# Will this change to a Trainium2 kernel pass its check?

The kernel runs 3 model parts in a row (unet, rnnt, qwen05) on the 8 cores of one Trainium2 chip. It is written with Tile and Bass and kept as a source tree under src/, which a build step joins into one file. The check builds it, runs it in the instruction-level simulator with the race detector on, and compares the outputs with a reference. The source before the change passes.

## The change

~~~diff
--- a/src/common/arena.py
+++ b/src/common/arena.py
@@ -3,7 +3,7 @@
 BYTES = {F32: 4, BF16: 2}
 BANK = 512
 KB = 1024
-SIZE = 207 * KB
+SIZE = 207 * KB + 512
 REGIONS = {
     "consts": (0, 1.75),
     "tables": (1.75, 12.5),
@@ -21,6 +21,7 @@
     "rnnt slots": (141.5, 151.75),
     "unet slots": (151.75, 161.75),
     "qwen weights 0": (162, 205),
+    "angles": (205, 207.5),
     "qwen slots": (162, 190),
 }
 class Arena:
--- a/src/common/groupnorm.py
+++ b/src/common/groupnorm.py
@@ -4,7 +4,7 @@
 def stats(k, s, parts, t):
     for i, part in enumerate(parts):
         s.dve.up(k.nc.vector.bn_stats(out=t.stats[:, i, :], in_=part))
-def run(k, s, parts, outs, t, gain, bias, func, pair, fill, pending=None):
+def run(k, s, parts, outs, t, gain, bias, func, bank, pending=None):
     nc, v, w, dve = k.nc, k.nc.vector, t.w, s.dve
     def then(inst):
         dve.wait(dve, dve.up(inst))
@@ -14,11 +14,8 @@
         then(v.tensor_add(w[:, 0:1], w[:, 0:1], pending))
     n = dve.up(v.scalar_tensor_tensor(out=w[:, 1:2], in0=w[:, 0:1], scalar=w[:, 0:1], in1=w[:, 1:2], op0=ALU.mult, op1=ALU.add))
     s.pe.wait(dve, n)
-    ps = pair[0:80, 1, 0:2]
+    ps = k.arena.banks(bank)[0:80, 0:2]
     dve.wait(s.pe, s.pe.up(nc.tensor.matmul(ps, lhsT=k.c.groups[:], rhs=w[:, 0:2], start=True, stop=True)))
-    for _ in range(fill[1]):
-        mm = nc.tensor.matmul(pair[:, 0, 0 : fill[0].shape[1]], lhsT=k.c.ident[:], rhs=fill[0], start=True, stop=True)
-    s.pe.up(mm)
     then(v.tensor_tensor(out=w[:, 2:4], in0=ps, in1=k.c.zero_eps[:], op=ALU.add))
     n = dve.up(v.scalar_tensor_tensor(out=w[:, 6:7], in0=w[:, 2:3], scalar=w[:, 2:3], in1=w[:, 3:4], op0=ALU.mult, op1=ALU.subtract, reverse1=True))
     s.pool.wait(dve, n)
--- a/src/qwen05/plan.py
+++ b/src/qwen05/plan.py
@@ -38,9 +38,10 @@
         self.gains = put("q_gains", [cf.ROWS, 4, cf.C], BF16)
         self.bv = put("q_bv", [128, 2, 128], BF16)
         self.rows, self.cols = put("q_rows", [4, 128], BF16), put("q_cols", [128, 4], F32)
-        put = k.arena.region("qwen work")
+        put = k.arena.region("angles")
         self.angles = [put(f"q_angle{i}", [128, 4, 32], BF16) for i in range(2)]
         self.angles4 = [put(f"q_angle4{i}", [128, 4, 4, 32], BF16) for i in range(2)]
+        put = k.arena.region("qwen work")
         self.p = [put(f"q_p{i}", [128, 512], BF16) for i in range(2)]
         self.pt = [put(f"q_pt{i}", [128, 512], BF16) for i in range(2)]
         self.sg = [put(f"q_sg{i}", [128, cf.HALF], F32) for i in range(2)]
--- a/src/schedule.py
+++ b/src/schedule.py
@@ -21,7 +21,7 @@
             qwen_tables.fixed(k, q)
         elif stage == "conv2":
             send(unet_load.third(k, u) + qwen_load.vectors(k, q))
-        elif stage == "norm3":
+        elif stage == "heads":
             qwen_tables.loaded(k, q)
         elif stage == "project":
             send(rnnt_load.first(k, r) + rnnt_load.second(k, r))
--- a/src/unet/config.py
+++ b/src/unet/config.py
@@ -6,6 +6,6 @@
 HEAD = 64
 LAST = 512
 MINE = 96
-FILL = (22, 32, 16)
+FILL = (18, 26, 20)
 GAINS = ("g_r1", "b_r1", "b_c1c", "time", "g_r2", "b_r2", "b_c2c", "g_at", "b_at", "b_o")
 
--- a/src/unet/layer.py
+++ b/src/unet/layer.py
@@ -15,10 +15,10 @@
     during("conv2")
     norms.third(k, p, pairs[1])
     k.table("Exp")
-    during("norm3")
     project.run(k, p)
     during("project")
     heads.run(k, p)
+    during("heads")
     leave.run(k, p)
     leave.send(k, p)
 
--- a/src/unet/norms.py
+++ b/src/unet/norms.py
@@ -10,28 +10,33 @@
 def banks(pair):
     return [pair[0:80, b, 0 : cf.HALF] for b in range(2)]
 def fill(k, p, n):
-    return k.arena.pairs[3], (p.xs[:].rearrange("p n c -> p (n c)"), cf.FILL[n])
+    bank = k.arena.banks(6)
+    with order.section(k, pe=[p.xs, k.c.ident, k.arena.pairs[3]]) as s:
+        for _ in range(cf.FILL[n]):
+            mm = k.nc.tensor.matmul(bank[:, 0:480], lhsT=k.c.ident[:], rhs=p.xs[:].rearrange("p n c -> p (n c)"), start=True, stop=True)
+        s.pe.up(mm)
 def send(k, p, n):
     for t, out in enumerate(p.every[n % 2]):
         k.x.gather(out[:], p.h[t :: cf.KT, :], "R p t -> S (R p) t")
+    fill(k, p, n)
 def open_section(k, p, source, turned=()):
-    small = [*p.norm, k.arena.pairs[3], k.c.groups, k.c.zero_eps, k.c.ident, p.xs]
+    small = [*p.norm, k.arena.pairs[3], k.c.groups, k.c.zero_eps]
     return order.section(k, pe=[*small, *turned], dve=[*small, *source], pool=[p.w, k.c.neg_half], act=[p.w, *source])
 def first(k, p):
     pair = k.arena.pairs[0]
     ps = turn.view(pair[:, 0, :], 80, cf.T)
-    with open_section(k, p, [pair, p.pend], [p.rows]) as s:
+    with open_section(k, p, [pair, p.pend], [p.rows, k.c.ident]) as s:
         groupnorm.stats(k, s, halves(ps), p)
         s.dve.wait(s.dve, columns.to_columns(k, s, p.cols[:], p.rows[:], 7))
         s.dve.up(k.nc.vector.tensor_add(p.pend[:], p.col["b_c1c"], p.col["time"]))
-        groupnorm.run(k, s, halves(ps), halves(p.h), p, p.col["g_r1"], p.col["b_r1"], ACTF.Silu, *fill(k, p, 0))
+        groupnorm.run(k, s, halves(ps), halves(p.h), p, p.col["g_r1"], p.col["b_r1"], ACTF.Silu, 7)
     send(k, p, 0)
     with order.section(k, dve=[pair, p.x]) as s:
         s.dve.up(k.nc.vector.tensor_copy(p.x[:], ps))
 def second(k, p, pair):
     with open_section(k, p, [pair, p.pend]) as s:
         groupnorm.stats(k, s, banks(pair), p)
-        groupnorm.run(k, s, banks(pair), halves(p.h), p, p.col["g_r2"], p.col["b_r2"], ACTF.Silu, *fill(k, p, 1), pending=p.pend[:])
+        groupnorm.run(k, s, banks(pair), halves(p.h), p, p.col["g_r2"], p.col["b_r2"], ACTF.Silu, 7, pending=p.pend[:])
     send(k, p, 1)
 def third(k, p, pair):
     with open_section(k, p, [p.x, pair, p.res]) as s:
@@ -39,7 +44,7 @@
             s.dve.up(k.nc.vector.scalar_tensor_tensor(out=part, in0=conv, scalar=p.col["b_c2c"], in1=part, op0=ALU.add, op1=ALU.add))
         s.dve.own()
         groupnorm.stats(k, s, halves(p.x), p)
-        groupnorm.run(k, s, halves(p.x), halves(p.h), p, p.col["g_at"], p.col["b_at"], ACTF.Identity, *fill(k, p, 2))
+        groupnorm.run(k, s, halves(p.x), halves(p.h), p, p.col["g_at"], p.col["b_at"], ACTF.Identity, 7)
         s.act.up(k.nc.scalar.activation(
             out=p.res[:].rearrange("c r (n s) -> c n r s", s=16), in_=p.x[:].rearrange("c (n r s) -> c n r s", n=6, s=16),
             func=ACTF.Identity, bias=p.col["b_o"], scale=1.0))
~~~

## Review

The change moves the q_angle tiles to a new region, moves qwen_tables.loaded to a later stage and pulls the PE fill out of groupnorm. What do the arena regions and the placement code in src/common/arena.py look like?

~~~text
$ cat -n src/common/arena.py | sed -n '1,80p'
1	from concourse import mybir
2	F32, BF16 = mybir.dt.float32, mybir.dt.bfloat16
3	BYTES = {F32: 4, BF16: 2}
4	BANK = 512
5	KB = 1024
6	SIZE = 207 * KB
7	REGIONS = {
8	    "consts": (0, 1.75),
9	    "tables": (1.75, 12.5),
10	    "unet weights": (12.5, 27.5),
11	    "rnnt rows": (12.5, 15.25),
12	    "qwen first": (15.25, 22.5),
13	    "rnnt weights": (27.5, 109),
14	    "unet gathers": (54, 62),
15	    "unet convs": (62, 67),
16	    "qwen weights 1": (27.5, 70.5),
17	    "qwen work": (70.75, 141.5),
18	    "unet work": (109, 145.5),
19	    "rnnt work": (109, 141.5),
20	    "rnnt vectors": (145.5, 151.5),
21	    "rnnt slots": (141.5, 151.75),
22	    "unet slots": (151.75, 161.75),
23	    "qwen weights 0": (162, 205),
24	    "qwen slots": (162, 190),
25	}
26	class Arena:
27	    def __init__(self, tc):
28	        self.nc = tc.nc
29	        self.slab = self.nc.alloc_sbuf_tensor("arena", [128, SIZE], mybir.dt.uint8)
30	        self.base = self.nc.sbuf_base - SIZE
31	        self.pairs = [self.nc.alloc_psum_tensor(f"banks{i}", [128, 2, BANK], F32) for i in range(4)]
32	    def banks(self, n):
33	        return self.pairs[n // 2][:, n % 2, :]
34	    def region(self, name):
35	        return Region(self, *(int(kb * KB) for kb in REGIONS[name]))
36	class Region:
37	    def __init__(self, arena, at, end):
38	        self.arena, self.at, self.end = arena, at, end
39	    def __call__(self, name, shape, dtype):
40	        size = BYTES[dtype]
41	        for n in shape[1:]:
42	            size *= n
43	        at, self.at = self.at, self.at + -(-size // 32) * 32
44	        assert at % 32 == 0 and self.at <= self.end, (name, self.at / KB, self.end / KB)
45	        return self.arena.nc.alloc_sbuf_tensor_at(name, list(shape), dtype, offset=self.arena.base + at)
~~~

arena.py gives SIZE as 207 KB before the change; angles would sit at 205 to 207.5, and the slab is one allocation. Hazards so far: SBUF capacity, shifted qwen work tiles over other regions, angles4 written later than before. Which tiles does plan.py place after the moved ones, and with what sizes?

~~~text
$ cat -n src/qwen05/plan.py | sed -n '1,80p'
1	from src.common.arena import BF16, F32
2	from src.qwen05 import config as cf
3	class Weights:
4	    def __init__(self, k, i):
5	        put = k.arena.region(f"qwen weights {i}")
6	        self.layer = i
7	        self.q, self.k, self.v = (put(f"q{i}_w{n}", [128, 7, 128], BF16) for n in "qkv")
8	        self.o = put(f"q{i}_wo", [128, 7, cf.C], BF16)
9	        self.gate, self.up = put(f"q{i}_wg", [128, 7, cf.HID], BF16), put(f"q{i}_wu", [128, 7, cf.HID], BF16)
10	        self.down = put(f"q{i}_wd", [128, 5, cf.C], BF16)
11	class Half:
12	    def __init__(self, put, first, slots, g):
13	        self.g, self.tiles = g, (2 * g, 2 * g + 1)
14	        name = lambda n: f"q{'ab'[g]}_{n}"
15	        self.x, self.h = put(name("x"), [cf.ROWS, cf.C], F32), put(name("h"), [cf.ROWS, cf.C], BF16)
16	        self.sq, self.norm = put(name("sq"), [cf.ROWS, cf.C], BF16), put(name("norm"), [cf.ROWS, 8], F32)
17	        self.hrows = [first(name(f"hrows{t}"), [128, cf.C], BF16) for t in range(2)]
18	        self.ht = put(name("ht"), [128, 7, cf.HALF], BF16)
19	        self.raw = [put(name(f"raw{i}"), [128, cf.HALF], BF16) for i in range(2)]
20	        self.t1 = [put(name(f"t1{i}"), [128, cf.HALF], BF16) for i in range(2)]
21	        self.t2 = [put(name(f"t2{i}"), [128, cf.HALF], BF16) for i in range(2)]
22	        self.q, self.k = put(name("q"), [128, cf.HALF], BF16), put(name("k"), [128, cf.HALF], BF16)
23	        self.v = put(name("v"), [128, 2, 128], BF16)
24	        self.soft = put(name("soft"), [128, 4, 4], F32)
25	        self.mix = [put(name(f"mix{t}"), [128, 128], BF16) for t in range(2)]
26	        self.mixes, self.mixt = put(name("mixes"), [cf.ROWS, 8, 128], BF16), put(name("mixt"), [128, 7, cf.ROWS], BF16)
27	        self.hid = put(name("hid"), [128, 5, cf.HALF], BF16)
28	        self.part = [put(name(f"part{t}"), [128, cf.C], BF16) for t in range(2)]
29	        self.parts = [put(name(f"parts{t}"), [128, cf.C], BF16) for t in range(2)]
30	        self.slots = slots(name("slots"), [cf.ROWS, 8, cf.C], BF16)
31	        self.shared = [*self.hrows, self.mixes, *self.parts, self.slots]
32	class Plan:
33	    def __init__(self, k):
34	        put = k.arena.region("tables")
35	        self.mask, self.perm = put("q_mask", [128, 128], BF16), put("q_perm", [128, 128], BF16)
36	        self.same, self.fold = put("q_same", [128, 16], F32), put("q_fold", [128, 2, cf.ROWS], BF16)
37	        self.cos, self.sin = put("q_cos", [128, cf.T], BF16), put("q_sin", [128, cf.T], BF16)
38	        self.gains = put("q_gains", [cf.ROWS, 4, cf.C], BF16)
39	        self.bv = put("q_bv", [128, 2, 128], BF16)
40	        self.rows, self.cols = put("q_rows", [4, 128], BF16), put("q_cols", [128, 4], F32)
41	        put = k.arena.region("qwen work")
42	        self.angles = [put(f"q_angle{i}", [128, 4, 32], BF16) for i in range(2)]
43	        self.angles4 = [put(f"q_angle4{i}", [128, 4, 4, 32], BF16) for i in range(2)]
44	        self.p = [put(f"q_p{i}", [128, 512], BF16) for i in range(2)]
45	        self.pt = [put(f"q_pt{i}", [128, 512], BF16) for i in range(2)]
46	        self.sg = [put(f"q_sg{i}", [128, cf.HALF], F32) for i in range(2)]
47	        first, slots = k.arena.region("qwen first"), k.arena.region("qwen slots")
48	        self.halves = [Half(put, first, slots, g) for g in range(2)]
49	        self.shared = [t for h in self.halves for t in h.shared]
~~~

In what order does src/schedule.py emit the stages?

~~~text
$ cat -n src/schedule.py | sed -n '1,70p'
1	from src.common.kernel import Kernel
2	from src.qwen05 import layer as qwen_layer
3	from src.qwen05 import load as qwen_load
4	from src.qwen05 import plan as qwen_plan
5	from src.qwen05 import tables as qwen_tables
6	from src.rnnt import layer as rnnt_layer
7	from src.rnnt import load as rnnt_load
8	from src.rnnt import plan as rnnt_plan
9	from src.unet import layer as unet_layer
10	from src.unet import load as unet_load
11	from src.unet import plan as unet_plan
12	MOVES = 49
13	def run(tc, ins, outs):
14	    k = Kernel(tc, ins, outs)
15	    u, r, q = unet_plan.Plan(k), rnnt_plan.Plan(k), qwen_plan.Plan(k)
16	    w = [qwen_plan.Weights(k, i) for i in range(2)]
17	    send = k.stream.send
18	    def in_unet(stage):
19	        if stage == "conv1":
20	            send(unet_load.second(k, u))
21	            qwen_tables.fixed(k, q)
22	        elif stage == "conv2":
23	            send(unet_load.third(k, u) + qwen_load.vectors(k, q))
24	        elif stage == "norm3":
25	            qwen_tables.loaded(k, q)
26	        elif stage == "project":
27	            send(rnnt_load.first(k, r) + rnnt_load.second(k, r))
28	    def in_qwen(i, stage):
29	        if i == 0 and stage == "columns":
30	            rnnt_layer.send(k, r)
31	        elif i == 0 and stage == "first":
32	            send(qwen_load.attention(k, w[1], 1))
33	            k.store(1, r.slots, range(4))
34	        elif i == 0 and stage == "second":
35	            send(qwen_load.mlp(k, w[1], 1)[:1])
36	        elif i == 0 and stage == "third":
37	            send(qwen_load.mlp(k, w[1], 1)[1:])
38	    with tc.manual_schedule(), k.x.open(u.shared + r.shared + q.shared, MOVES):
39	        send(unet_load.first(k, u))
40	        k.table("Silu")
41	        unet_layer.run(k, u, in_unet)
42	        send(rnnt_load.third(k, r))
43	        k.table("Sigmoid")
44	        rnnt_layer.steps(k, r, u.y, u.yrows)
45	        k.table("Exp")
46	        send(qwen_load.attention(k, w[0], 0) + qwen_load.mlp(k, w[0], 0))
47	        k.store(0, u.slots, range(6))
48	        rnnt_layer.mlp(k, r, q.halves)
49	        qwen_layer.run(k, q, w, in_qwen)
50	        for h in q.halves:
51	            k.store(2, h.slots, h.tiles)
~~~

schedule.py shows rnnt loads sent at project, ahead of the new place of loaded. Which tiles does qwen_tables.loaded read and write?

~~~text
$ cat -n src/qwen05/tables.py | sed -n '1,70p'
1	from concourse import mybir
2	from src.common import columns
3	from src.common import order
4	from src.common.arena import BF16
5	from src.qwen05 import config as cf
6	ALU = mybir.AluOpType
7	def fixed(k, p):
8	    g = k.nc.gpsimd
9	    with order.section(k, pool=[p.mask, p.perm, p.fold, k.c.ident, k.c.ident32, p.same]) as s:
10	        s.pool.up(g.memset(p.mask[:], 0.0))
11	        for b in range(4):
12	            s.pool.up(g.tensor_copy(p.perm[:, b * 32 : b * 32 + 32], k.c.ident[:, (b ^ 1) * 32 : (b ^ 1) * 32 + 32]))
13	        s.pool.up(g.memset(p.fold[:], 0.0))
14	        s.pool.up(g.tensor_copy(p.same[:], k.c.ident32[:, 0:16]))
15	        s.pool.own()
16	        for r in range(1, 8):
17	            s.pool.up(g.tensor_tensor(out=p.same[:], in0=p.same[:], in1=k.c.ident32[:, 16 * r : 16 * r + 16], op=ALU.add))
18	            s.pool.own()
19	        s.pool.up(g.affine_select(out=p.mask[:], in_=p.mask[:], pattern=[[-1, 128]], compare_op=ALU.is_ge, fill=cf.MASKED, base=0, channel_multiplier=1))
20	        for i in range(2):
21	            s.pool.up(g.tensor_copy(p.fold[:, i, 16 * i : 16 * i + 16], p.same[:]))
22	def loaded(k, p):
23	    nc, v, pairs = k.nc, k.nc.vector, k.arena.pairs
24	    dve = [p.cols, *p.angles, *p.angles4, p.cos, p.sin, *pairs[2:]]
25	    with order.section(k, pe=[p.rows, k.c.ident, *p.angles4, *pairs[2:]], dve=dve) as s:
26	        s.dve.wait(s.dve, columns.to_columns(k, s, p.cols[:], p.rows[:], 7))
27	        for i in (0, 2):
28	            s.dve.up(v.tensor_scalar_mul(p.cols[:, i : i + 1], p.cols[:, i : i + 1], 0.125))
29	        for n, (src, wide, out, signs) in enumerate(((p.angles[0], p.angles4[0], p.cos, (1, 1)), (p.angles[1], p.angles4[1], p.sin, (-1, 1)))):
30	            for b in range(4):
31	                count = s.dve.up(v.tensor_scalar_mul(wide[:, :, b, :], src[:], float(signs[b % 2])))
32	            s.pe.wait(s.dve, count)
33	            ps = k.arena.banks(5 + n).bitcast(BF16)
34	            for i in range(4):
35	                mm = nc.tensor.transpose(ps[:, i * 128 : i * 128 + 128], wide[:, i, :, :].rearrange("p b c -> p (b c)"), k.c.ident[:])
36	            s.dve.wait(s.pe, s.pe.up(mm))
37	            s.dve.up(v.tensor_copy(out[:], ps[:, 0:512]))
~~~

The sections carry the waits between engines. How does order.section record reads and writes of tiles and emit waits?

~~~text
$ cat -n src/common/order.py | sed -n '1,80p'
1	from contextlib import contextmanager
2	class Line:
3	    def __init__(self, tc, engine, name):
4	        self.engine, self.sem, self.n = engine, tc.alloc_semaphore(name), 0
5	    def up(self, inst):
6	        inst.then_inc(self.sem, 1)
7	        self.n += 1
8	        return self.n
9	    def wait(self, other, n):
10	        if n > 0:
11	            self.engine.wait_ge(other.sem, n)
12	    def own(self):
13	        self.wait(self, self.n)
14	class Lines:
15	    def __init__(self, tc):
16	        nc = tc.nc
17	        self.pe, self.act, self.dve = Line(tc, nc.tensor, "pe"), Line(tc, nc.scalar, "act"), Line(tc, nc.vector, "dve")
18	        self.pool = Line(tc, nc.gpsimd, "pool")
19	        self.early = []
20	    def finished(self, line, n, *tensors):
21	        self.early.append((line, n, tensors))
22	@contextmanager
23	def section(k, **uses):
24	    done, lines = {}, k.lines
25	    lines.early = []
26	    for name in uses:
27	        getattr(lines, name).n = 0
28	    with k.tc.tile_critical(done=done):
29	        yield lines
30	        for line, n, tensors in [(getattr(lines, e), getattr(lines, e).n, t) for e, t in uses.items()] + lines.early:
31	            done.setdefault((line.sem, n), []).extend(t[:] for t in tensors)
~~~

order.py resets the line counts in each section and hands pairs of semaphore and count to tile_critical. The capacity of SBUF is not yet shown by any line. Which lines of docs give the usable bytes of a partition?

~~~text
$ grep -rnE '20[78](\.[0-9]+)? ?K|192 ?K|2129|2119|SBUF (size|capacity)|per partition|reserved' docs
(library or docs, not printed)
~~~

docs memories/01-sbuf.md gives about 207.87 KiB usable, above 207.5. The section code names pairs and banks as plain tensors. Which lines of src/ use the PSUM pairs, the banks or the xs tile?

~~~text
$ grep -rnE 'pairs|banks\(|\bxs\b|p\.norm|self\.norm' src
src/qwen05/down.py:5:    nc, ps = k.nc, k.arena.pairs[2 + i]
src/qwen05/tables.py:23:    nc, v, pairs = k.nc, k.nc.vector, k.arena.pairs
src/qwen05/tables.py:24:    dve = [p.cols, *p.angles, *p.angles4, p.cos, p.sin, *pairs[2:]]
src/qwen05/tables.py:25:    with order.section(k, pe=[p.rows, k.c.ident, *p.angles4, *pairs[2:]], dve=dve) as s:
src/qwen05/tables.py:33:            ps = k.arena.banks(5 + n).bitcast(BF16)
src/qwen05/project.py:7:    nc, v, pairs, at = k.nc, k.nc.vector, k.arena.pairs, slice(h.g * cf.HALF, (h.g + 1) * cf.HALF)
src/qwen05/project.py:8:    qk, swapped, rows = pairs[3], pairs[2], pairs[1]
src/qwen05/plan.py:16:        self.sq, self.norm = put(name("sq"), [cf.ROWS, cf.C], BF16), put(name("norm"), [cf.ROWS, 8], F32)
src/qwen05/mixed.py:7:    nc, bank, turned, pair, n = k.nc, k.arena.pairs[2][:, 0, :], k.arena.pairs[2], k.arena.pairs[1], cf.ROWS
src/qwen05/columns.py:6:    nc, pairs = k.nc, (k.arena.pairs[0], k.arena.pairs[3])
src/qwen05/columns.py:7:    with order.section(k, pe=[*h.hrows, k.c.ident, *pairs], act=[h.ht, *pairs], dve=[h.ht, *pairs]) as s:
src/qwen05/columns.py:8:        for i, pair in enumerate(pairs):
src/qwen05/fold.py:5:    nc, pair = k.nc, k.arena.pairs[1]
src/qwen05/up.py:8:    pairs = [k.arena.pairs[(tiles.start + m) % 4] for m in range(len(hts))]
src/qwen05/up.py:9:    with order.section(k, pe=[w.gate, w.up, h.ht, *pairs], act=[*pairs, *p.sg], dve=[*pairs, *p.sg, h.hid]) as s:
src/qwen05/up.py:11:            ps, sg, at = pairs[m], p.sg[m % 2], tiles.start + m
src/qwen05/heads.py:15:    pairs = k.arena.pairs
src/qwen05/heads.py:17:    pe = [h.q, *known, p.mask, k.c.ident, *p.p, *p.pt, *pairs]
src/qwen05/heads.py:18:    with norm.section(k, other, pe, [*pairs[:3], h.soft, *p.p, *p.pt], [*pairs, h.soft, *p.pt]) as s:
src/common/arena.py:31:        self.pairs = [self.nc.alloc_psum_tensor(f"banks{i}", [128, 2, BANK], F32) for i in range(4)]
src/common/arena.py:32:    def banks(self, n):
src/common/arena.py:33:        return self.pairs[n // 2][:, n % 2, :]
src/common/columns.py:4:    ps = k.arena.banks(bank)
src/common/attend.py:15:    nc, pairs, banks = k.nc, k.arena.pairs, k.arena.banks
src/common/attend.py:21:            it, ps, rows = items[n], pairs[n % 2], items[n].q.shape[1]
src/common/attend.py:42:            it, ps, rows = items[n], banks(4 + n % 2).bitcast(BF16), items[n].q.shape[1]
src/common/attend.py:47:            turned[n] = s.pe.up(turn.blocks(k, banks(4 + n % 2), [p[n % 2][0:rows, r * 128 : r * 128 + 128] for r in range(tiles)], rows))
src/common/attend.py:56:            ps, w = banks(6 + n % 2)[0:rows, 0:64], soft[0:rows, n, :]
src/rnnt/drive.py:7:    v, pairs = k.nc.vector, k.arena.pairs
src/rnnt/drive.py:8:    with order.section(k, pe=[p.w_in, x, *pairs[:2]], dve=[p.drive, p.cols, p.xb, xrows, p.bias, *pairs[:2]]) as s:
src/rnnt/drive.py:11:            ps, n = k.arena.banks(b), m1 - m0
src/rnnt/down.py:5:    nc, pair, xs = k.nc, k.arena.pairs[0], [h.x for h in halves]
src/rnnt/down.py:6:    with order.section(k, pe=[p.w_down, p.hid, pair], dve=[pair, p.xb, p.yrows, *xs], act=[*xs, p.yrows]) as s:
src/rnnt/down.py:14:        for x, at in zip(xs, (0, 32)):
src/rnnt/first.py:6:    nc, pairs, banks = k.nc, k.arena.pairs, k.arena.banks
src/rnnt/first.py:7:    with order.section(k, pe=[p.rows, *p.hc, k.c.ident, *pairs[2:]], dve=[p.cols, p.state0, p.cell, *pairs[2:]]) as s:
src/rnnt/first.py:10:            s.dve.wait(s.pe, s.pe.up(turn.blocks(k, banks(bank), [rows[:, m * 128 : m * 128 + 128] for m in range(cf.KT)], cf.SEQ)))
src/rnnt/first.py:11:            s.dve.up(nc.vector.tensor_copy(out[:], turn.view(banks(bank), 128, cf.KT * cf.SEQ)))
src/rnnt/lstm.py:9:            k.arena.banks(bank)[:, 0 : (m1 - m0) * 16], lhsT=k.c.ident32[:], rhs=p.drive[:, i, m0:m1, :].rearrange("p m s -> p (m s)"), start=True, stop=False)
src/rnnt/lstm.py:12:    ps = k.arena.banks(bank)
(92 lines in all)
~~~

norms now have a fill section on pe alone. Where do the docs say how a critical section with done clears or reuses semaphores?

~~~text
$ grep -rnE 'tile_critical.*done|done=|done\b.*semaphore|semaphore.*\bdone\b' docs/trainium-docs/programming-models
(library or docs, not printed)
~~~

The grep pointed to docs 02-tile.md lines 118 to 160. Does Tile order the entry of a section against earlier waits on the same semaphores?

~~~text
$ cat -n docs/trainium-docs/programming-models/02-tile.md | sed -n '116,180p'
(library or docs, not printed)
~~~

02-tile.md says Tile orders aliases at the edges of a section, not within one, and an increment waits for the previous count, which closes the fill counts. The shift of 2560 bytes moves each half's x; src/rnnt/down.py names both xs and w_down. Where does the rnnt plan place w_down, hid, xb and yrows?

~~~text
$ cat -n src/rnnt/plan.py | sed -n '1,32p'
1	from src.common.arena import BF16, F32
2	from src.rnnt.config import VECTORS
3	COUNT = sum(n for _, n in VECTORS)
4	class Plan:
5	    def __init__(self, k):
6	        put = k.arena.region("rnnt weights")
7	        self.w_in, self.w_back = put("r_win", [128, 5, 2560], BF16), put("r_wback", [128, 5, 2560], BF16)
8	        self.w_o = put("r_wo", [128, 5, 640], BF16)
9	        self.w_up, self.w_down = put("r_wup", [128, 5, 1280], BF16), put("r_wdown", [128, 10, 640], BF16)
10	        put = k.arena.region("rnnt vectors")
11	        self.rows, self.cols = put("r_rows", [COUNT, 128], BF16), put("r_cols", [128, COUNT], F32)
12	        self.bias = put("r_bias", [64, 2, 640], BF16)
13	        self.hc = [put("r_h0", [16, 640], BF16), put("r_c0", [16, 640], BF16)]
14	        put = k.arena.region("rnnt rows")
15	        self.yrows, self.yout = put("r_yrows", [64, 640], BF16), put("r_yout", [64, 640], BF16)
16	        put = k.arena.region("rnnt work")
17	        self.state0, self.cell = put("r_state0", [128, 80], BF16), put("r_cell", [128, 80], F32)
18	        self.drive = put("r_drive", [128, 4, 20, 16], F32)
19	        self.sig, self.sigo = put("r_sig", [128, 160], F32), put("r_sigo", [128, 80], F32)
20	        self.cand, self.out = put("r_cand", [128, 80], F32), put("r_out", [128, 80], F32)
21	        self.fc, self.ig = put("r_fc", [128, 80], F32), put("r_ig", [128, 80], F32)
22	        self.trail = put("r_trail", [128, 5, 64], BF16)
23	        self.xb, self.x1 = put("r_xb", [64, 2, 320], F32), put("r_x1", [64, 2, 320], F32)
24	        self.stats, self.mv, self.w = put("r_stats", [64, 2, 6], F32), put("r_mv", [64, 2], F32), put("r_w", [64, 4], F32)
25	        self.hn, self.h = put("r_hn", [64, 640], BF16), put("r_h", [128, 5, 64], BF16)
26	        self.hid = put("r_hid", [128, 10, 64], BF16)
27	        self.slots = k.arena.region("rnnt slots")("r_slots", [64, 8, 640], BF16)
28	        self.shared = [self.slots]
29	        at, self.col = 0, {}
30	        for name, n in VECTORS:
31	            self.col[name] = self.cols[:, at : at + n]
32	            at += n
~~~

In what order does src/rnnt/down.py read w_down on PE and write the x tiles of the halves?

~~~text
$ cat -n src/rnnt/down.py | sed -n '1,20p'
1	from src.common import matmul
2	from src.common import order
3	from src.rnnt import config as cf
4	def run(k, p, halves):
5	    nc, pair, xs = k.nc, k.arena.pairs[0], [h.x for h in halves]
6	    with order.section(k, pe=[p.w_down, p.hid, pair], dve=[pair, p.xb, p.yrows, *xs], act=[*xs, p.yrows]) as s:
7	        outs = [pair[0 : cf.ROWS, b, 0 : cf.HALF] for b in range(2)]
8	        done = [s.pe.up(mm) for mm in matmul.wide(k, outs, p.w_down, p.hid, cf.UP, cf.HALF)]
9	        for b in range(2):
10	            s.dve.wait(s.pe, done[b])
11	            n = s.dve.up(nc.vector.tensor_add(p.yrows[:, b * cf.HALF : (b + 1) * cf.HALF], outs[b], p.xb[:, b, :]))
12	        s.act.wait(s.dve, n)
13	        s.dve.wait(s.dve, n)
14	        for x, at in zip(xs, (0, 32)):
15	            s.dve.up(nc.vector.tensor_copy(x[:, 0:640], p.yrows[at : at + 32, :]))
16	            s.act.up(nc.scalar.copy(x[:, 640:896], p.yrows[at : at + 32, 0:256]))
17	def send(k, p):
18	    with order.section(k, dve=[p.yrows, p.yout]) as s:
19	        s.dve.up(k.nc.vector.tensor_copy(p.yout[:], p.yrows[:]))
20	    k.x.gather(p.slots[:], p.yout[:], "R t c -> S t R c")
~~~

down.py waits for both PE counts before it writes x. What values have the constants in the config files, which set the tile sizes?

~~~text
$ grep -rnE '^[A-Z_, ]+ = ' src
src/qwen05/norm.py:5:ALU, ACTF = mybir.AluOpType, mybir.ActivationFunctionType
src/qwen05/config.py:1:T = 512
src/qwen05/config.py:2:C = 896
src/qwen05/config.py:3:KT = 7
src/qwen05/config.py:4:HALF = 256
src/qwen05/config.py:5:ROWS = 32
src/qwen05/config.py:6:WIDE = 448
src/qwen05/config.py:7:HEAD = 64
src/qwen05/config.py:8:HEADS = 7
src/qwen05/config.py:9:HID = 608
src/qwen05/config.py:10:HT = ((0, 128), (128, 128), (256, 128), (384, 128), (512, 96))
src/qwen05/config.py:11:EPS = 1e-6
src/qwen05/config.py:12:MASKED = -(2.0**100)
src/qwen05/layer.py:10:FIRST, LAST = slice(0, 3), slice(3, 5)
src/qwen05/tables.py:6:ALU = mybir.AluOpType
src/qwen05/project.py:5:ALU, ACTF = mybir.AluOpType, mybir.ActivationFunctionType
src/qwen05/columns.py:4:SPLIT = ((0, 4), (4, 7))
src/qwen05/up.py:5:ACTF = mybir.ActivationFunctionType
src/qwen05/load.py:3:TILES = "(k p) c -> p k c"
src/schedule.py:12:MOVES = 49
src/common/arena.py:3:BYTES = {F32: 4, BF16: 2}
src/common/arena.py:4:BANK = 512
src/common/arena.py:5:KB = 1024
src/common/arena.py:6:SIZE = 207 * KB
src/common/arena.py:7:REGIONS = {
src/common/stream.py:2:RING = 12
src/common/consts.py:3:ALU = mybir.AluOpType
src/common/consts.py:4:EPS = 1e-6
src/common/exchange.py:2:GROUPS = [list(range(8))]
src/common/groupnorm.py:3:ALU = mybir.AluOpType
src/common/attend.py:6:ALU, ACTF, AX = mybir.AluOpType, mybir.ActivationFunctionType, mybir.AxisListType
src/rnnt/drive.py:5:ALU = mybir.AluOpType
src/rnnt/config.py:1:C = 640
src/rnnt/config.py:2:HALF = 320
src/rnnt/config.py:3:KT = 5
src/rnnt/config.py:4:SEQ = 16
src/rnnt/config.py:5:STEPS = 4
src/rnnt/config.py:6:ROWS = SEQ * STEPS
src/rnnt/config.py:7:GATES = 20
src/rnnt/config.py:8:GROUPS = ((0, 10), (10, 15), (15, 20))
(70 lines in all)
~~~

x of half b lies at 106784 to 110368 and w_down at 98560 to 111360; that overlap is ordered inside the section of down.py. For the moved mixes and parts the argument rests on data flow, likely sound; src/qwen05/layer.py was not read. Does the changed kernel pass?

## Verdict

1. The change moves the angle tiles to 205-207.5 KB, shifts the other qwen work tiles down 2560 bytes, runs loaded after heads, and makes the PE fill a section after each send.
2. Memory: two angles of 256 bytes and two angles4 of 1024 fill 2560 bytes exactly. SIZE is 212480; docs 01-sbuf.md gives about 207.87 KiB usable. No region of arena.py overlaps 205-207.5, so rnnt loads sent earlier cannot overwrite angles.
3. Shift: x of half b lies at 106784-110368, over w_down (98560-111360). down.py lines 9-16 wait for both PE counts before x is written. Tile orders aliases at section edges.
4. Remote writes: the moved mixes and parts lie over rnnt weights, rnnt work and old unet work. Another core's write likely follows the hrows exchange, which follows down on this core; layer.py was not read, so this stays partly open.
5. Fill: pe lists xs, ident and pairs[3]; the statistics stay in bank 7 and fill in bank 6. Line 157 of 02-tile.md makes increments wait for the previous section's count, so the pe count is safe. The DVE waits on pe in groupnorm come before the fill.
6. loaded: vectors are sent at conv2, before it; its pairs are listed. No cycle was found.
7. The greatest risk is step 4; it likely comes out ordered.

Forecast: passes.

## The check

~~~text
tile_stack_unet_rnnt_qwen05.py: 49 modules, 1260 lines
Relative error of output 0 in the simulator: 2.677e-03
Relative error of output 1 in the simulator: 3.647e-03
Relative error of output 2 in the simulator: 4.148e-03
1 passed
~~~

## What the pass rests on

The changed kernel passed with errors of 2.677e-03, 3.647e-03 and 4.148e-03, which does not show why. The new place of loaded lies behind the rnnt sends, so the separate region for angles carries that move. What does the check report when the region lies at its old bytes again?

The region angles at 205 to 207.5 KB keeps the q_angle tiles out of r_wback while they wait for loaded at heads. The sends at project fill r_wback from 53760 to 79360. With angles at 70.75 KB (72448 to 75008) the load of r_wback is ordered after the load of the angles, but before loaded reads them. DVE should then read bytes last written through r_wback, so the check of reads should stop the run. A missing wait is not expected, since Tile orders aliases at section edges.

~~~diff
--- a/src/common/arena.py
+++ b/src/common/arena.py
@@ -21,7 +21,7 @@
     "rnnt slots": (141.5, 151.75),
     "unet slots": (151.75, 161.75),
     "qwen weights 0": (162, 205),
-    "angles": (205, 207.5),
+    "angles": (70.75, 73.25),
     "qwen slots": (162, 190),
 }
 class Arena:
~~~

Bad read: the build should succeed, and the simulator should stop at src/qwen05/tables.py line 31, where DVE reads q_angle0 on bytes last written through r_wback, likely reported as potentially conflicting with that tensor or uninitialized.

~~~text
tile_stack_unet_rnnt_qwen05.py: 49 modules, 1260 lines
E   concourse.bass_interp.WorkerFailure: Worker process crashed during simulation: 1 (exit code 1), 2 (exit code 1), 3 (exit code 1), 4 (exit code 1), 5 (exit code 1), 6 (exit code 1), 7 (exit code 1), 8 (exit code 1)
E   Worker 1 raised RuntimeError: Attempt to read data for sbuf tensor timed_kernel/q_angle0_205 (id: 107) accessed memory that's potentially conflicting with
E     - timed_kernel/r_wback_165 (debug: Some(OpDebugInfo(OpDebugInfoData { op_name: None, tensorizer_id: None, filename: Some("tile_stack_unet_rnnt_qwen05.py"), lineno: Some(49), bass_funcname: Some("common_arena__Region.__call__"), kernel_name: Some("test_tile_stack_unet_rnnt_qwen05:timed_kernel"), 
E    [len(self.mem_ids) = 184]
E   caused by RuntimeError: in instruction I-1105: OpDebugInfo(OpDebugInfoData { op_name: None, tensorizer_id: None, filename: Some("tile_stack_unet_rnnt_qwen05.py"), lineno: Some(642), bass_funcname: Some("qwen05_tables__loaded"), kernel_name: Some("test_tile_stack_unet_rnnt_qwen05:timed_kernel"), 
E   (The other workers' errors are in this exception's `raised`, and on stderr.)
1 failed
~~~

## Why

The change passes with src/schedule.py emitting qwen_tables.loaded at heads, after the rnnt sends at project, and with src/common/arena.py placing the angle tiles at 205 to 207.5 KB, outside r_wback (53760 to 79360). Putting the region back at 70.75 KB, with nothing else altered, stopped the run in loaded: q_angle0 was read on memory potentially conflicting with r_wback. That run bears out the separate bytes. The runs do not isolate the pe fill section, the larger SIZE, or the 2560-byte shift of the other qwen work tiles, including mixes and parts.

In these versions, angle tiles sharing bytes with r_wback failed when loaded came after the send that fills r_wback, and held when it came before that send; with separate bytes, loaded held after it.

Read before the verdict: src/common/arena.py:1-80, src/qwen05/plan.py:1-80, src/schedule.py:1-70, src/qwen05/tables.py:1-70, src/common/order.py:1-80, docs/trainium-docs/programming-models/02-tile.md:116-180, src/rnnt/plan.py:1-32, src/rnnt/down.py:1-20.
